# Will this change to a Trainium2 kernel pass its check?

The kernel runs 3 model parts in a row (gpt2xl, stablelm, starcoder3) on the 8 cores of one Trainium2 chip. It is written with Tile and Bass and kept as a source tree under src/, which a build step joins into one file. The check builds it, runs it in the instruction-level simulator with the race detector on, and compares the outputs with a reference. The source before the change passes.

## The change

~~~diff
--- a/src/schedule.py
+++ b/src/schedule.py
@@ -76,80 +76,88 @@
         up.run(m, s, 0, high, [(f,) for f in range(4)])
         mark = finish.run(m, s, (0, 1), low, c2.STATS, enter2.statistics(m, s))
         centred = enter2.centre(m, s, mark)
+        down2.residual(m, s, centred[0])
         up.run(m, s, 0, high, [(f,) for f in range(4, 7)])
         enter2.turn(m, s, centred, low[0])
     enter2.gather(m, x)
     exchanges.send_y0(m, x)
 def ahead(m, x):
     low, high = m.bank[0:4], m.bank[4:8]
-    block(m, x, 5, high)
-    block(m, x, 2, low, lambda s: project3.load(m, s))
+    block(m, x, 5, high, lambda s: project3.load(m, s))
     with section(m, "ahead") as s:
-        ready = ahead2.hidden(m, s, m.bank[4:7])
-        first = ahead2.down(m, s, 0, (m.bank[7], m.bank[0]), ready)
-        second = ahead2.down(m, s, 1, m.bank[1:3], ready)
+        zeros = down2.select(m, s, m.hidA, slice(0, 64))
+        ready = (*ahead2.hidden(m, s, m.bank[0:3]), zeros)
+        first = ahead2.down(m, s, 0, (m.bank[3], m.bank[4]), ready)
+        second = ahead2.down(m, s, 1, (m.bank[5], m.bank[6]), ready)
         first(s)
     enter3.gather_parts(m, x, 0)
     with section(m, "ahead_b") as s:
         second(s)
     enter3.gather_parts(m, x, 1)
-    block(m, x, 3, high, lambda s: enter3.selectors(m, s))
-    block(m, x, 4, low)
-    m.todo.add(hidden2.units(m, m.bank[5:8]) + down2.units(m, (m.bank[7], m.bank[5], m.bank[6])))
+    block(m, x, 2, low, lambda s: enter3.selectors(m, s))
+    m.todo.add(hidden2.units(m, m.bank[5:8]))
 def starcoder3_enter(m, x):
+    low, high = m.bank[0:4], m.bank[4:8]
     with section(m, "rows3") as s:
         mark = enter3.sums(m, s, m.bank[4])
-        weights(m, s, [(m.wo3, "starcoder3_w_o")])
         m.todo.fill(s)
         mark = enter3.spread(m, s, mark, m.bank[0])
         m.todo.fill(s)
         mark = enter3.centre(m, s, mark, m.bank[0])
         h3 = enter3.turn(m, s, mark, m.bank[1])
+        m.todo.fill(s)
         project3.run(m, s, h3, m.bank[2])
-def starcoder3_wait(m, x):
+        m.todo.flush(s)
     project3.scatter(m, x)
     down2.scatter_a(m, x)
+    block(m, x, 3, high)
+    block(m, x, 4, low)
+def starcoder3_attend(m, x):
+    past, new = m.bank[1:3], m.bank[3]
+    with section(m, "scores3") as s:
+        turned = rotary3.key(m, s)
+        q = rotary3.query(m, s, m.bank[0])
+        keys3.load(m, s, m.V3, "v_past", q)
+        weights(m, s, [(m.wo3, "starcoder3_w_o")])
+        m.todo.fill(s)
+        views, marks = scores3.past_scores(m, s, q, past)
+        m.todo.fill(s)
+        new_mark = scores3.new_scores(m, s, rotary3.key_columns(m, s, m.bank[4], turned), new)
+        m.todo.fill(s)
+        m.todo.flush(s)
+        m.act.tick(m.nc.scalar.activation(m.warm, m.minus_half, mybir.ActivationFunctionType.Exp))
+        s.last(m.act, m.warm, m.minus_half)
+    with section(m, "values3") as s:
+        down2.select(m, s, m.hid2, slice(64, 192))
+        mark = scores3.minus_max(m, s, views, marks, new_mark, new, past, m.bank[0])
+        warm.keep(m, s, m.bank[5], 3)
+        marks = scores3.exponentials(m, s, views, mark, new, past)
+        warm.keep(m, s, m.bank[5], 2)
+        values3.run(m, s, marks, m.bank[4], m.bank[0])
+    values3.gather(m, x)
     with section(m, "finish_b") as s:
         m.todo.fill(s, 2)
         finish.run(m, s, (2, 3, 4, 5), m.bank[0:4], c1.CHUNKS)
         m.todo.fill(s, 3)
     exchanges.gather_rest(m, x)
     exchanges.store_y0(m)
-    with section(m, "own3") as s:
-        enter3.own_columns(m, s)
-        m.stream.load(s, m.bo3w, [(m.bo3w, m.ins["starcoder3_b_o"][None, :].partition_broadcast(24))])
-        m.todo.fill(s, 3)
-def starcoder3_attend(m, x):
-    past, new = m.bank[1:3], m.bank[3]
-    with section(m, "scores3") as s:
-        turned = rotary3.key(m, s)
-        views, marks = scores3.past_scores(m, s, rotary3.query(m, s, m.bank[0]), past)
-        m.todo.fill(s)
-        new_mark = scores3.new_scores(m, s, rotary3.key_columns(m, s, m.bank[4], turned), new)
-        m.todo.flush(s)
-        m.act.tick(m.nc.scalar.activation(m.warm, m.minus_half, mybir.ActivationFunctionType.Exp))
-        s.last(m.act, m.warm, m.minus_half)
-        keys3.load(m, s, m.V3, "v_past", new_mark)
-    exchanges.store_rest(m)
-    with section(m, "values3") as s:
-        mark = scores3.minus_max(m, s, views, marks, new_mark, new, past, m.bank[0])
-        m.todo.fill(s)
-        marks = scores3.exponentials(m, s, views, mark, new, past)
-        m.todo.fill(s, 3)
-        values3.run(m, s, marks, m.bank[4], m.bank[0])
-        m.todo.flush(s)
-    values3.gather(m, x)
+def starcoder3_leave(m, x):
+    m.todo.add(down2.units(m, (m.bank[5], m.bank[6], m.bank[7])))
     for n in range(2):
+        with section(m, f"down2_{n}") as s:
+            if not n:
+                enter3.own_columns(m, s)
+                m.stream.load(s, m.bo3w, [(m.bo3w, m.ins["starcoder3_b_o"][None, :].partition_broadcast(24))])
+            m.todo.fill(s, 2)
+            m.todo.flush(s)
         down2.scatter_b(m, x, n)
-    with section(m, "warm3") as s:
-        warm.keep(m, s, m.bank[7], 8)
-def starcoder3_leave(m, x):
     with section(m, "output3") as s:
-        output3.run(m, s, m.bank[6])
+        output3.run(m, s, m.bank[4])
     output3.gather(m, x)
     with section(m, "finish2") as s:
         down2.finish(m, s, m.bank[0])
     down2.send(m, x)
+    exchanges.store_rest(m)
     output3.store(m)
     down2.store(m)
 def phase(m, sems, outs, *stages):
@@ -169,6 +177,6 @@
     phase(m, 3, m.h2T, gpt2xl_middle)
     gpt2xl_up(m)
     phase(m, 5, [*m.recv[0:2], m.h1T, m.y0all], gpt2xl_down)
-    phase(m, 8, [*m.recv[2:6], m.p16, m.p8], ahead, starcoder3_enter)
-    phase(m, 12, [m.recvA, m.recvB, m.q72, m.kn, m.vn, m.mixall, m.y0rest, m.y1a, m.y1b, m.y2], starcoder3_wait, starcoder3_attend, starcoder3_leave)
+    phase(m, 15, [*m.recv[2:6], m.p16, m.p8, m.q72, m.kn, m.vn, m.mixall, m.recvA, m.y0rest], ahead, starcoder3_enter, starcoder3_attend)
+    phase(m, 5, [m.recvB, m.y1a, m.y1b, m.y2], starcoder3_leave)
 
--- a/src/stablelm/ahead.py
+++ b/src/stablelm/ahead.py
@@ -1,7 +1,6 @@
 from concourse import mybir
 from src.common import flip, gemm
 from src.stablelm import config as c
-from src.stablelm.down import residual
 ACT = mybir.ActivationFunctionType
 ALU = mybir.AluOpType
 def tiles(m, s, weights, bank, first=0):
@@ -31,9 +30,8 @@
     s.last(m.dve, m.siluA, m.hidA, *(b.f32 for b in banks))
     return marks
 def down(m, s, n, banks, ready):
-    chains = [[(m.hidA[0:c.frows(f), f, :], m.wd2[0:c.frows(f), f, a:a + 512], 0) for f in range(c.FT)] + residual(m, slice(0, 64), a)
-              for a in (1024 * n, 1024 * n + 512)]
-    outs, mark = gemm.beside(m, s, c.NA, 512, banks, chains, ready[0], later={3: ready[1]})
+    chains = [[(m.hidA[0:c.drows(f), f, :], m.wd2[0:c.drows(f), f, a:a + 512]) for f in range(c.FT)] for a in (1024 * n, 1024 * n + 512)]
+    outs, mark = gemm.beside(m, s, c.NA, 512, banks, chains, ready[0], later={3: ready[1], 5: ready[2]})
     def follow(s):
         for g, line in enumerate((m.dve, m.act)):
             flip.copied(m, s, line, m.partA[n][:, 512 * g:512 * g + 512], outs[g], mark, banks[g])
--- a/src/stablelm/config.py
+++ b/src/stablelm/config.py
@@ -8,4 +8,6 @@
 STATS = [(0, 448), (448, 384), (832, 384), (1216, 384)]
 def frows(f):
     return min(128, FF - 128 * f)
+def drows(f):
+    return 128 if f < 5 else 96
 
--- a/src/stablelm/down.py
+++ b/src/stablelm/down.py
@@ -16,14 +16,20 @@
                 table[r, 16 + a, 64 + 16 * r + a] = 1
     t = m.nc.inline_tensor(table.astype(ml_dtypes.bfloat16), "t_selectors")
     m.stream.load(s, m.sel, [(m.sel[OWN, :], t[bass.ds(m.pid, 1)].rearrange("r p n -> (r p) n"))])
-def residual(m, cols, a):
-    sel, y, cut = m.sel[OWN, cols], m.y0[OWN, :], min(512, c.DIN - a)
-    return [(sel, y[:, a:a + cut], 0)] + ([(sel, y[:, 0:512 - cut], cut)] if cut < 512 else [])
+def residual(m, s, ready):
+    m.pool.wait(ready)
+    m.pool.tick(m.nc.gpsimd.tensor_copy(m.wd2[OWN, 5, 0:c.DIN], m.y0[OWN, :]))
+    m.pool.tick(m.nc.gpsimd.tensor_copy(m.wd2[OWN, 5, c.DIN:c.D], m.y0[OWN, 0:c.D - c.DIN]))
+    s.last(m.pool, m.wd2, m.y0)
+def select(m, s, hid, cols):
+    mark = m.pool.tick(m.nc.gpsimd.tensor_copy(hid[OWN, 5, :], m.sel[OWN, cols]))
+    s.last(m.pool, hid, m.sel)
+    return mark
 def chunk(m, n, bank, s):
     m.todo.flush(s)
     a, ps = 512 * n, bank.f32[:, 0:512]
-    pairs = [(m.hid2[0:c.frows(f), f, :], m.wd2[0:c.frows(f), f, a:a + 512], 0) for f in range(c.FT)]
-    mark = gemm.chain(m, s, ps, bank, pairs + residual(m, slice(64, 192), a), later={4: m.silu_free[0], 5: m.silu_free[1]})
+    pairs = [(m.hid2[0:c.drows(f), f, :], m.wd2[0:c.drows(f), f, a:a + 512]) for f in range(c.FT)]
+    mark = gemm.chain(m, s, ps, bank, pairs, later={4: m.silu_free[0], 5: m.silu_free[1]})
     return lambda s: flip.copied(m, s, (m.dve, m.act)[n % 2], m.part2[n // 2][:, a % 1024:a % 1024 + 512], ps, mark, bank)
 def units(m, banks):
     return [partial(chunk, m, n, banks[n % len(banks)]) for n in range(4)]
--- a/src/stablelm/plan.py
+++ b/src/stablelm/plan.py
@@ -11,15 +11,15 @@
     m.gained = p("gained", "E", 12288, [128, 256], F32)
     m.h1own = [p(f"h1own{j}", "G", 13952 + 512 * j, [128, c.KT, 16]) for j in range(2)]
     m.h1T = p("h1T", "E", 0, [128, 16, 256])
-    m.siluA = p("siluA", "F", 11136, [128, c.FT, c.NA], F32)
-    m.hidA = p("hidA", "B", 41504, [128, c.FT, c.NA])
+    m.siluA = p("siluA", "E", 8960, [128, c.FT, c.NA], F32)
+    m.hidA = p("hidA", "E", 8192, [128, c.FT, c.NA])
     m.partA = [p(f"partA{n}", "F", 2048 * n, [64, c.D // 2]) for n in range(2)]
     m.recvA = p("recvA", "F", 12672, [64, c.D])
-    m.hid2 = p("hid2", "G", 0, [128, c.FT, c.NB])
-    m.silu = [p(f"silu{i}", "G", 1536 + 512 * i, [128, c.NB], F32) for i in range(2)]
+    m.hid2 = p("hid2", "G", 5376, [128, c.FT, c.NB])
+    m.silu = [p(f"silu{i}", "G", 6912 + 512 * i, [128, c.NB], F32) for i in range(2)]
     m.part2 = [p(f"part2{n}", "B", 2048 * n, [128, 1024]) for n in range(2)]
-    m.recvB = p("recvB", "G", 2560, [128, c.D])
-    m.y1 = p("y1own", "G", 6656, [24, c.D])
+    m.recvB = p("recvB", "G", 0, [128, c.D])
+    m.y1 = p("y1own", "C", 0, [24, c.D])
     m.st2 = p("st2", "K", 1824, [96, 5, 6], F32)
     m.mv2 = p("mv2", "K", 2272, [96, 4], F32)
 
--- a/src/starcoder3/plan.py
+++ b/src/starcoder3/plan.py
@@ -4,10 +4,10 @@
     p = m.arena.place
     m.KT3 = p("KT3", "A", 24576, [128, c.PAIRS, c.NJ, 128])
     m.Kn = p("Kn", "E", 0, [128, c.PAIRS, c.NJ, 128])
-    m.V3 = p("V3", "E", 0, [128, c.PAIRS, c.NJ, 128])
+    m.V3 = p("V3", "B", 3584, [128, c.PAIRS, c.NJ, 128])
     m.w3 = p("w3", "B", 0, [128, c.KT, 448])
     m.w3s = p("w3s", "E", 13312, [128, 2, c.KT, 32])
-    m.b3w = p("b3w", "B", 42272, [24, 448])
+    m.b3w = p("b3w", "E", 10496, [24, 448])
     m.p16 = p("p16", "D", 12800, [128, c.DIN])
     m.p8 = p("p8", "D", 16896, [128, c.DIN // 2])
     m.wo3 = p("wo3", "B", 21504, [128, c.KT, 384])
@@ -32,28 +32,28 @@
     m.q72 = p("q72", "F", 16768, [72, 128], F32)
     m.kn = p("kn", "F", 17280, [3, 256], F32)
     m.vn = p("vn", "F", 18304, [3, 256], F32)
-    m.mixall = p("mixall", "B", 39936, [128, 8, 72])
-    m.y2 = p("y2", "E", 0, [24, 8, 384])
+    m.mixall = p("mixall", "B", 41504, [128, 8, 72])
+    m.y2 = p("y2", "E", 8192, [24, 8, 384])
+    m.turn = [p(f"turn{i}", "D", 13824 + 512 * i, [72, 128], F32) for i in range(2)]
+    m.turn += [p(f"turn{i}", "D", 12800 + i * 1024, [3, 256], F32) for i in (2, 3)]
+    m.qr = p("qr", "D", 16896, [72, 128])
+    m.kr = p("kr", "D", 17152, [3, 256])
+    m.vnb = p("vnb", "D", 17664, [3, 256])
+    m.kT3 = p("kT3", "D", 18176, [128, 2, 3])
+    m.qT3 = p("qT3", "D", 18208, [128, 72])
+    m.mx3 = [p(f"mx3{i}", "D", 18368 + 160 * i, [128, 72]) for i in range(3)]
+    m.P3 = p("P3", "G", 0, [128, c.NJ, c.NS])
+    m.pnew = p("pnew", "G", 1600, [3, 72])
+    m.mixT3 = p("mixT3", "G", 1760, [128, 72])
+    m.rs = p("rs", "G", 1920, [128, 72], F32)
+    m.snb = p("snb", "G", 2208, [3, 72])
+    m.diag = p("diag", "G", 2368, [72, 72])
+    m.neg72 = p("neg72", "G", 2528, [72, 1], F32)
     m.y3low = p("y3low", "H", 3712, [24, 384], F32)
-    m.y3 = p("y3", "D", 0, [24, 384])
-    m.x3own = p("x3own", "D", 1024, [24, 384])
-    m.turn = [p(f"turn{i}", "D", 6912 + 512 * i, [72, 128], F32) for i in range(2)]
-    m.turn += [p(f"turn{i}", "D", i * 1024, [3, 256], F32) for i in (2, 3)]
-    m.P3 = p("P3", "D", 4096, [128, c.NJ, c.NS])
-    m.pnew = p("pnew", "D", 5696, [3, 72])
-    m.mixT3 = p("mixT3", "D", 5856, [128, 72])
-    m.rs = p("rs", "D", 6016, [128, 72], F32)
-    m.vnb = p("vnb", "D", 6400, [3, 256])
-    m.qr = p("qr", "D", 7936, [72, 128])
-    m.kr = p("kr", "D", 9984, [3, 256])
-    m.qT3 = p("qT3", "D", 10496, [128, 72])
-    m.kT3 = p("kT3", "D", 10656, [128, 2, 3])
-    m.mx3 = [p(f"mx3{i}", "D", 10688 + 160 * i, [128, 72]) for i in range(3)]
-    m.snb = p("snb", "D", 11168, [3, 72])
-    m.diag = p("diag", "D", 11328, [72, 72])
-    m.neg72 = p("neg72", "D", 11488, [72, 1], F32)
-    m.bo3w = p("bo3w", "D", 11520, [24, 384])
-    m.mixc = p("mixc", "D", 14848, [128, 24, 24])
+    m.y3 = p("y3", "C", 4096, [24, 384])
+    m.x3own = p("x3own", "C", 4864, [24, 384])
+    m.bo3w = p("bo3w", "C", 5632, [24, 384])
+    m.mixc = p("mixc", "C", 6400, [128, 24, 24])
     m.cosb = p("cosb", "K", 3040, [72, 64])
     m.sinb = p("sinb", "K", 3168, [72, 64])
     m.ss = p("ss", "K", 3296, [72, 2, 64], F32)
~~~

## Review

The diff moves many tiles between the lettered regions of the arena, for example hidA and siluA to E, V3 to B and y1own to C, and shifts hid2 within G. Which tiles does src/stablelm/plan.py place, and at which region and byte offset?

~~~text
$ grep -rnE 'p\(f?"|arena|\.place\(' src/stablelm/plan.py
1:from src.common.arena import F32
4:    p = m.arena.place
5:    m.wg = p("wg", "C", 0, [128, c.KT, 640])
6:    m.wu = p("wu", "C", 20480, [128, c.KT, 640])
7:    m.wgu = p("wgu", "C", 40960, [128, c.KT, 128])
8:    m.wd2 = p("wd2", "A", 0, [128, c.FT, c.D])
9:    m.sel = p("sel", "G", 14976, [96, c.NA + c.NB])
10:    m.xhatl = p("xhatl", "E", 8192, [96, c.D])
11:    m.gained = p("gained", "E", 12288, [128, 256], F32)
12:    m.h1own = [p(f"h1own{j}", "G", 13952 + 512 * j, [128, c.KT, 16]) for j in range(2)]
13:    m.h1T = p("h1T", "E", 0, [128, 16, 256])
14:    m.siluA = p("siluA", "F", 11136, [128, c.FT, c.NA], F32)
15:    m.hidA = p("hidA", "B", 41504, [128, c.FT, c.NA])
16:    m.partA = [p(f"partA{n}", "F", 2048 * n, [64, c.D // 2]) for n in range(2)]
17:    m.recvA = p("recvA", "F", 12672, [64, c.D])
18:    m.hid2 = p("hid2", "G", 0, [128, c.FT, c.NB])
19:    m.silu = [p(f"silu{i}", "G", 1536 + 512 * i, [128, c.NB], F32) for i in range(2)]
20:    m.part2 = [p(f"part2{n}", "B", 2048 * n, [128, 1024]) for n in range(2)]
21:    m.recvB = p("recvB", "G", 2560, [128, c.D])
22:    m.y1 = p("y1own", "G", 6656, [24, c.D])
23:    m.st2 = p("st2", "K", 1824, [96, 5, 6], F32)
24:    m.mv2 = p("mv2", "K", 2272, [96, 4], F32)
~~~

Those lines give one plan: xhatl lies in E from 8192, where the diff now puts hidA, siluA and b3w, and wg opens C at 0, where it puts y1own. Which other tiles under src/ are placed in a region?

~~~text
$ grep -rnE ' p\(f?"|place\(|REGION|"[A-K]": |\bOWN =' src
src/main.py:23:    tables.place(m)
src/main.py:24:    plan1.place(m)
src/main.py:25:    plan2.place(m)
src/main.py:26:    plan3.place(m)
src/starcoder3/plan.py:3:def place(m):
src/starcoder3/plan.py:5:    m.KT3 = p("KT3", "A", 24576, [128, c.PAIRS, c.NJ, 128])
src/starcoder3/plan.py:6:    m.Kn = p("Kn", "E", 0, [128, c.PAIRS, c.NJ, 128])
src/starcoder3/plan.py:7:    m.V3 = p("V3", "E", 0, [128, c.PAIRS, c.NJ, 128])
src/starcoder3/plan.py:8:    m.w3 = p("w3", "B", 0, [128, c.KT, 448])
src/starcoder3/plan.py:9:    m.w3s = p("w3s", "E", 13312, [128, 2, c.KT, 32])
src/starcoder3/plan.py:10:    m.b3w = p("b3w", "B", 42272, [24, 448])
src/starcoder3/plan.py:11:    m.p16 = p("p16", "D", 12800, [128, c.DIN])
src/starcoder3/plan.py:12:    m.p8 = p("p8", "D", 16896, [128, c.DIN // 2])
src/starcoder3/plan.py:13:    m.wo3 = p("wo3", "B", 21504, [128, c.KT, 384])
src/starcoder3/plan.py:14:    m.gb3 = p("gb3", "K", 1408, [128, 12, 4])
src/starcoder3/plan.py:15:    m.stage3 = p("stage3", "H", 1024, [12, 512])
src/starcoder3/plan.py:16:    m.pick8 = p("pick8", "K", 3808, [128, 48])
src/starcoder3/plan.py:22:    m.x3 = p("x3", "D", 12800, [128, 512])
src/starcoder3/plan.py:23:    m.xhat3 = p("xhat3", "D", 13824, [128, 512])
src/starcoder3/plan.py:24:    m.gained3 = p("gained3", "D", 14848, [128, c.KT, 24], F32)
src/starcoder3/plan.py:25:    m.h3T = p("h3T", "D", 17152, [128, c.KT, 24])
src/starcoder3/plan.py:26:    m.spread = [p("spread0", "G", 13952, [128, 2, 128], F32), p("spread1", "D", 18944, [128, 2, 128], F32)]
src/starcoder3/plan.py:27:    m.st3 = p("st3", "K", 1952, [128, 6], F32)
src/starcoder3/plan.py:28:    m.mv3 = p("mv3", "K", 2272, [128, 4], F32)
src/starcoder3/plan.py:29:    m.q3 = p("q3", "B", 0, [24, 448], F32)
src/starcoder3/plan.py:30:    m.q3low = p("q3low", "B", 1792, [24, 448], F32)
src/starcoder3/plan.py:32:    m.q72 = p("q72", "F", 16768, [72, 128], F32)
src/starcoder3/plan.py:33:    m.kn = p("kn", "F", 17280, [3, 256], F32)
src/starcoder3/plan.py:34:    m.vn = p("vn", "F", 18304, [3, 256], F32)
src/starcoder3/plan.py:35:    m.mixall = p("mixall", "B", 39936, [128, 8, 72])
src/starcoder3/plan.py:36:    m.y2 = p("y2", "E", 0, [24, 8, 384])
src/starcoder3/plan.py:37:    m.y3low = p("y3low", "H", 3712, [24, 384], F32)
src/starcoder3/plan.py:38:    m.y3 = p("y3", "D", 0, [24, 384])
src/starcoder3/plan.py:39:    m.x3own = p("x3own", "D", 1024, [24, 384])
src/starcoder3/plan.py:42:    m.P3 = p("P3", "D", 4096, [128, c.NJ, c.NS])
src/starcoder3/plan.py:43:    m.pnew = p("pnew", "D", 5696, [3, 72])
src/starcoder3/plan.py:44:    m.mixT3 = p("mixT3", "D", 5856, [128, 72])
src/starcoder3/plan.py:45:    m.rs = p("rs", "D", 6016, [128, 72], F32)
src/starcoder3/plan.py:46:    m.vnb = p("vnb", "D", 6400, [3, 256])
src/starcoder3/plan.py:47:    m.qr = p("qr", "D", 7936, [72, 128])
(131 lines in all)
~~~

Which instructions surround the sections of the kernel in src/schedule.py, where the diff changes the order?

~~~text
$ cat -n src/schedule.py | sed -n '1,80p'
1	from concourse import mybir
2	from src.common import consts, exchange, warm
3	from src.common.lines import section
4	from src.common.stream import tiled
5	from src.gpt2xl import attention, down, exchanges, finish, front, head24, loads, norm2, pads, project, up, vectors
6	from src.gpt2xl import config as c1
7	from src.stablelm import ahead as ahead2
8	from src.stablelm import config as c2
9	from src.stablelm import down as down2
10	from src.stablelm import enter as enter2
11	from src.stablelm import hidden as hidden2
12	from src.starcoder3 import constants as constants3
13	from src.starcoder3 import enter as enter3
14	from src.starcoder3 import keys as keys3
15	from src.starcoder3 import output as output3
16	from src.starcoder3 import project as project3
17	from src.starcoder3 import rotary as rotary3
18	from src.starcoder3 import scores as scores3
19	from src.starcoder3 import values as values3
20	def weights(m, s, names, *after):
21	    for dst, name in names:
22	        m.stream.load(s, dst, tiled(dst, m.ins[name]), *after)
23	def prologue(m):
24	    front.start(m)
25	    vectors.first(m)
26	    consts.make(m)
27	    scratch = m.mixT.rearrange("p k t -> p (k t)")
28	    consts.pick(m, scratch[:, 0:128].rearrange("p (r a) -> p r a", r=8))
29	    constants3.pick8(m, scratch[:, 128:192].rearrange("p (r a) -> p r a", r=8))
30	    constants3.make(m)
31	    pads.first(m)
32	def gpt2xl_attention(m, x):
33	    head24.gather(m, x)
34	    state = ({}, {}, {})
35	    attention.run_a(m, state)
36	    exchanges.scatter_mix(m, x, 0)
37	    attention.run_b(m, state)
38	    exchanges.scatter_mix(m, x, 1)
39	    with section(m, "own") as s:
40	        project.residual(m, s)
41	        constants3.signed_sine(m, s)
42	    with section(m, "b_down") as s:
43	        loads.bias_down(m, s)
44	    with section(m, "head24") as s:
45	        head24.attend(m, s, m.bank[0:5])
46	def gpt2xl_middle(m, x):
47	    with section(m, "project") as s:
48	        mixT = project.turned(m, s, m.bank[0:2])
49	        keys3.load(m, s, m.Kn, "k_past", m.pe.mark())
50	        hidden2.gate_weights(m, s)
51	        pads.repeated(m, s)
52	        mark = project.multiply(m, s, mixT, m.bank[2:6])
53	        norm2.run(m, s, mark, m.bank[6:8] + m.bank[0:2])
54	    exchanges.gather_h2(m, x)
55	    with section(m, "keys") as s:
56	        norm2.with_bias(m, s)
57	        keys3.turn(m, s, m.bank[2:6])
58	def gpt2xl_up(m):
59	    def loads_of_the_next(mark):
60	        weights(m, s, [(m.wd2, "stablelm_w_down")], mark)
61	        hidden2.up_weights(m, s)
62	        down2.load_selectors(m, s)
63	    with section(m, "up1") as s:
64	        up.run(m, s, 1, m.bank[0:4], ((0, 1, 2, 3), (4, 5, 6)), loads_of_the_next)
65	def block(m, x, b, banks, before=None):
66	    with section(m, f"down{b}") as s:
67	        if before:
68	            before(s)
69	        down.run(m, s, b, banks)
70	    exchanges.scatter_part(m, x, b)
71	def gpt2xl_down(m, x):
72	    low, high = m.bank[0:4], m.bank[4:8]
73	    block(m, x, 0, high)
74	    block(m, x, 1, low)
75	    with section(m, "up0") as s:
76	        up.run(m, s, 0, high, [(f,) for f in range(4)])
77	        mark = finish.run(m, s, (0, 1), low, c2.STATS, enter2.statistics(m, s))
78	        centred = enter2.centre(m, s, mark)
79	        up.run(m, s, 0, high, [(f,) for f in range(4, 7)])
80	        enter2.turn(m, s, centred, low[0])
~~~

The grep reached the placements of src/starcoder3/plan.py up to line 47 and did not show the region sizes; src/schedule.py:20-80 shows wd2 loaded during up1. From the m.arena of src/stablelm/plan.py:4, which tiles does src/gpt2xl/plan.py place?

~~~text
$ grep -rnE ' p\(|range\(' src/gpt2xl/plan.py
5:    m.hT = [p(f"hT{h}", "D", h * 9984, [128, c.KT, c.HALF]) for h in range(2)]
9:    m.wqk = [p(f"wqk{i}", "E", 3328 * i, [128, c.KT, 128]) for i in range(3)]
10:    m.wv = p("wv", "E", 9984, [128, c.KT, 192])
11:    m.w24 = p("w24", "E", 14976, [128, c.KT, 192])
12:    m.xt = [p(f"xt{b}", "A", 3200 * b, [128, c.D]) for b in range(c.BLOCKS)]
13:    m.xhat = [p(f"centred{i}", "F", 3072 + 3200 * i, [128, c.D]) for i in range(3)]
14:    m.PT = [p(f"PT{i}", "F", 7680 + 4608 * i, [128, 6, c.HALF]) for i in range(2)]
15:    m.mix = [p(f"mix{h}", "F", 16896 + 1536 * h, [128, 3, 192]) for h in range(2)]
16:    m.mixown = p("mixown", "F", 0, [96, 8, 192])
17:    m.mixT = p("mixT", "F", 4096, [128, c.KT, 96])
18:    m.xhat2 = p("xhat2", "F", 7680, [96, c.D])
19:    m.h2own = p("h2own", "F", 10880, [128, 2, c.KT, 48])
20:    m.part = [p(f"part{i}", "F", 4736 + 3200 * i, [128, c.D]) for i in range(2)]
21:    m.QT = [p(f"QT{h}", "G", 2304 * h, [128, c.SLOTS, c.HALF]) for h in range(2)]
22:    m.KTr = [p(f"KTr{h}", "G", 4608 + 2304 * h, [128, c.SLOTS, c.HALF]) for h in range(2)]
23:    m.V = p("V", "G", 9216, [128, c.BLOCKS, c.SLOTS, 65])
24:    m.hid = [p(f"hid{h}", "G", 5376 * h, [128, 6, c.HALF]) for h in range(2)]
25:    m.hid6 = [p(f"hid6{h}", "G", 5376 * h + 4608, [128, c.HALF]) for h in range(2)]
26:    m.y0 = p("y0own", "G", 10752, [96, c.D])
27:    m.xres = p("xres", "H", 0, [96, c.D], F32)
28:    m.wo = p("wo", "A", 0, [128, c.KT, c.D])
29:    m.wup = p("wup", "B", 0, [128, c.KT, c.FF])
30:    m.wdn = p("wdn", "B", 21504, [128, 6, c.D])
31:    m.wdn6 = p("wdn6", "B", 40704, [128, 400])
32:    m.wup6 = p("wup6", "F", 13408, [128, c.KT, 128])
33:    m.rowd = p("rowd", "G", 10752, [96, c.D])
34:    m.stage1 = p("stage1", "H", 0, [26, 128])
35:    m.stage1b = p("stage1b", "H", 256, [3, 128])
36:    m.stage1c = p("stage1c", "H", 512, [33, 128])
40:    m.negm = p("negm", "K", 2432, [128, c.SLOTS, c.BLOCKS])
42:    m.bv = p("bv", "K", 2528, [128, 192])
45:    m.xown = p("xown", "C", 0, [96, c.D])
46:    m.rowb = p("rowb", "C", 3200, [96, c.D])
47:    m.hTown = p("hTown", "C", 6400, [128, c.KT, 96])
48:    m.b24 = p("b24", "C", 8896, [96, 192])
49:    m.qkv24 = p("qkv24", "C", 9280, [96, 192])
50:    m.kT24 = p("kT24", "C", 9664, [64, 96])
51:    m.tables = [p(f"table{i}", "C", 9856 + 3072 * i, [96, 768], F32) for i in range(2)]
52:    m.bounds = [p(f"bound{i}", "C", 16000 + 32 * i, [96, 1], F32) for i in range(4)]
53:    m.masks24 = [p(f"mask24{i}", "C", 16128 + 1536 * i, [96, 768]) for i in range(2)]
(48 lines in all)
~~~

The lines showed hid at G 5376 times h, hid6 at 5376 times h plus 4608, and y0own in G at 10752. Hazard one: hid2 and silu move to G 5376 to 7936, inside hid1, and todo.add precedes blocks 3 and 4 in the diff. Which half of hid does each block read in down.run?

~~~text
$ cat -n src/gpt2xl/down.py | sed -n '1,40p'
1	from src.common import flip
2	from src.gpt2xl import config as c
3	def run(m, s, b, banks):
4	    nc, at, hid, hid6 = m.nc, 128 * (c.place(b) % 3), m.hid[c.place(b) // 3], m.hid6[c.place(b) // 3]
5	    for n, (a, size) in enumerate(c.CHUNKS):
6	        m.pe.wait(*banks[n].freed)
7	        for f in range(6):
8	            nc.tensor.matmul(banks[n].f32[:, 0:size], hid[:, f, at:at + 128], m.wdn[:, f, a:a + size], start=f == 0, stop=False)
9	    marks = []
10	    for n, (a, size) in enumerate(c.CHUNKS):
11	        rows = slice(32 * n, 32 * n + 32)
12	        marks.append(m.pe.tick(nc.tensor.matmul(banks[n].f32[:, 0:size], hid6[rows, at:at + 128], m.wdn6[rows, :], start=False, stop=True,
13	                                                tile_position=(32 * n, 0))))
14	        s.last(m.pe, banks[n].f32)
15	    s.last(m.pe, hid, hid6, m.wdn, m.wdn6)
16	    for n, (a, size) in enumerate(c.CHUNKS):
17	        flip.copied(m, s, (m.dve, m.act)[n % 2], m.part[b % 2][:, a:a + size], banks[n].f32[:, 0:size], marks[n], banks[n])
~~~

Lines 3-17 showed that block b reads m.hid and m.hid6 at index c.place(b) // 3, so the number of the block alone does not show the half. Which order does c.place give?

~~~text
$ grep -rnE '^OWN|def place|^D, |^D =|^DIN|^FF|^KT|^FT|^NA|^NB|^HALF|^NJ|^NS|^PAIRS|^ORDER|return .*(b|order)|place\(|hidden2?\.units|REGIONS|frows|\bsel\b' src
src/main.py:23:    tables.place(m)
src/main.py:24:    plan1.place(m)
src/main.py:25:    plan2.place(m)
src/main.py:26:    plan3.place(m)
src/starcoder3/config.py:2:KT = 24
src/starcoder3/config.py:4:PAIRS, NJ = 6, 11
src/starcoder3/config.py:5:NS = 72
src/starcoder3/plan.py:3:def place(m):
src/schedule.py:98:    m.todo.add(hidden2.units(m, m.bank[5:8]) + down2.units(m, (m.bank[7], m.bank[5], m.bank[6])))
src/common/arena.py:28:    def place(self, name, zone, at, shape, dtype=BF16):
src/common/tables.py:3:def place(m):
src/build.py:14:NAME = (SRC / "NAME").read_text().strip()
src/build.py:20:    return SRC.parent / (module.replace(".", "/") + ".py")
src/build.py:47:        self.prefix = "" if name == "src.main" else name.removeprefix("src.").replace(".", "_") + "__"
src/build.py:177:        return any(x == b or (x not in seen and needs(x, b, seen)) for x in LOADED[a].strong - {a})
src/build.py:181:    def place(name):
src/build.py:186:                place(x)
src/build.py:191:            place(name)
src/build.py:195:        where.append((len(out), name.replace(".", "/") + ".py"))
src/gpt2xl/norm1.py:5:    return m.xown if b == 6 else m.xt[b], m.st[b % 2][0:n, :, :], m.mv[b % 2][0:n, :], m.xhat[b % 3][0:n, :]
src/gpt2xl/norm1.py:8:    return norm.scales(m, s, mv, c.EPS, norm.stats(m, s, x, c.CHUNKS, st, mv, (loaded, mv_free)), bias=False)[0]
src/gpt2xl/norm1.py:13:    return [lambda k, r, at=at: m.cols1[0:r, at + k:at + k + 1] for at in (gain, bias)]
src/gpt2xl/norm1.py:21:    return flip.scaled(m, s, ps, dst, gains, biases, cols, first=m.act), ps[-1][1]
src/gpt2xl/down.py:4:    nc, at, hid, hid6 = m.nc, 128 * (c.place(b) % 3), m.hid[c.place(b) // 3], m.hid6[c.place(b) // 3]
src/gpt2xl/config.py:3:KT = 13
src/gpt2xl/config.py:4:OWN = 16
src/gpt2xl/config.py:6:FF = 800
src/gpt2xl/config.py:7:FT = 7
src/gpt2xl/config.py:12:def place(b):
src/gpt2xl/config.py:13:    return (b - 2) % 6
src/gpt2xl/config.py:16:def frows(f):
src/gpt2xl/project.py:21:    return a, b, pad
src/gpt2xl/front.py:4:ORDER = ("S0 S1 C0 S2 T0 C1 S3 T1 V0 C2 S4 T2 v0 V1 C3 S5 T3 v1 V2 C4 A0 v2 T4 C5 S6 A1 T5 C6 A2 T6 "
src/gpt2xl/exchanges.py:4:        lo = 16 * c.place(3 * half + blocks[0])
src/gpt2xl/head24.py:13:    return flip.scaled(m, s, ps, lambda k: m.hTown[0:c.krows(k), k, :], gains, biases, cols, first=m.act)
src/gpt2xl/plan.py:3:def place(m):
src/gpt2xl/vectors.py:11:    return m.stream.load(s, m.bv, [(m.bv, own[None, :].partition_broadcast(128))])
src/gpt2xl/finish.py:7:    lo, n = 16 * c.place(blocks[0]), 16 * len(blocks)
src/gpt2xl/loads.py:5:    return m.stream.load(s, m.xt[b], [(m.xt[b], m.ins["gpt2xl_x"][128 * b:128 * b + 128, :])], by=by)
src/gpt2xl/loads.py:19:    parts = [(m.xown[16 * c.place(b):16 * c.place(b) + 16, :], m.ins["gpt2xl_x"][bass.ds(m.pid * 16 + 128 * b, 16), :]) for b in range(c.BLOCKS)]
(59 lines in all)
~~~

The lines gave c.place(b) as (b - 2) % 6, so blocks 0, 1 and 5 read hid1 and blocks 2, 3 and 4 read hid0; m.hid2 at G 5376 lies in hid1. What waits and silu slots do the hidden2.units use, named in the diff?

~~~text
$ cat -n src/stablelm/hidden.py | sed -n '1,60p'
1	from functools import partial
2	from concourse import mybir
3	from src.common import gemm
4	from src.common.stream import tiled
5	from src.stablelm import config as c
6	ACT = mybir.ActivationFunctionType
7	ALU = mybir.AluOpType
8	def gate_weights(m, s):
9	    m.stream.load(s, m.wg, tiled(m.wg, m.ins["stablelm_w_gate"][:, 0:640]))
10	def up_weights(m, s):
11	    g, u = m.ins["stablelm_w_gate"], m.ins["stablelm_w_up"]
12	    m.stream.load(s, m.wu, tiled(m.wu, u[:, 0:640]))
13	    m.stream.load(s, m.wgu, tiled(m.wgu[:, :, 0:64], g[:, 640:704]) + tiled(m.wgu[:, :, 64:128], u[:, 640:704]))
14	def units(m, banks):
15	    chains = [(f, up) for f in range(c.FT) for up in (False, True)][:2 * c.FT - 1]
16	    return [partial(chain, m, f, up, banks[n % len(banks)]) for n, (f, up) in enumerate(chains)]
17	def chain(m, f, up, bank, s):
18	    w, cols = (m.wgu, slice(0, 128)) if f == 5 else (m.wu if up else m.wg, slice(128 * f, 128 * f + 128))
19	    ps, tmp, r = bank.f32[:, 0:c.NB], m.silu[f % 2], c.frows(f)
20	    mark = gemm.chain(m, s, ps, bank, [(w[:, k, cols], m.h1T[:, 4:12, 16 * k:16 * k + 16]) for k in range(c.KT)])
21	    def follow(s):
22	        if not up:
23	            m.act.wait(mark, *m.silu_free[f % 2])
24	            m.silu_ready[f % 2] = m.act.tick(m.nc.scalar.activation(tmp[0:r, :], ps[0:r, :], ACT.Silu))
25	            bank.freed = (m.silu_ready[f % 2],)
26	            s.last(m.act, bank.f32, tmp)
27	        if up or f == 5:
28	            m.dve.wait(mark, m.silu_ready[f % 2])
29	            for here, there in ((slice(0, 64), slice(64, 128)), (slice(64, 128), slice(0, 64))):
30	                inst = m.nc.vector.tensor_tensor(m.hid2[0:r, f, there], tmp[0:r, here], ps[128 - r:128, here], ALU.mult)
31	            d = m.dve.tick(inst)
32	            bank.freed, m.silu_free[f % 2] = (d,), (d,)
33	            s.last(m.dve, bank.f32, tmp, m.hid2)
34	    return follow
~~~

Lines 18-33 showed that silu_free holds the mark of the vector engine, while the pool now writes rows OWN of hid2 in select, whose mark values3 drops. Hazard two: chunk may read hid2 before that copy. What does section, imported in src/schedule.py:3, do at entry and exit?

~~~text
$ cat -n src/common/lines.py | sed -n '1,80p'
1	from contextlib import contextmanager
2	class Line:
3	    def __init__(self, m, name, engine, step=1):
4	        self.name, self.e, self.sem, self.step = name, engine, m.tc.alloc_semaphore("line_" + name), step
5	        self.n, self.seen, self.part = 0, {}, None
6	    def tick(self, inst):
7	        inst.then_inc(self.sem, self.step)
8	        self.n += self.step
9	        return self, self.n, self.part
10	    def wait(self, *marks):
11	        for mark in marks:
12	            if mark is None or mark[2] != self.part or self.seen.get(mark[0].name, 0) >= mark[1]:
13	                continue
14	            self.seen[mark[0].name] = mark[1]
15	            self.e.wait_ge(mark[0].sem, mark[1])
16	    def mark(self):
17	        return self, self.n, self.part
18	    def settle(self):
19	        self.wait(self.mark())
20	class Section:
21	    def __init__(self, m, serial):
22	        self.m, self.ends, self.serial = m, {}, serial
23	    def last(self, line, *tensors):
24	        for t in tensors:
25	            name = t.tensor.name
26	            self.ends.setdefault(name, [self.m.arena.whole[name], {}])[1][line.name] = (line, line.n)
27	    def fill(self, done):
28	        for t, by in self.ends.values():
29	            for line, n in by.values():
30	                done.setdefault((line.sem, n), []).append(t)
31	        for line in self.m.lines:
32	            if line.n:
33	                done.setdefault((line.sem, line.n), [])
34	@contextmanager
35	def section(m, name):
36	    done, s = {}, Section(m, m.sections)
37	    m.sections += 1
38	    for line in m.lines:
39	        line.n, line.seen, line.part = 0, {}, s.serial
40	    with m.tc.tile_critical(name=name, done=done):
41	        yield s
42	        s.fill(done)
43	def make(m):
44	    nc = m.nc
45	    m.sections = 0
46	    m.pe, m.act, m.dve, m.pool, m.sp = (
47	        Line(m, n, e) for n, e in (("pe", nc.tensor), ("act", nc.scalar), ("dve", nc.vector), ("pool", nc.gpsimd), ("sp", nc.sync)))
48	    m.lines = [m.pe, m.act, m.dve, m.pool, m.sp]
~~~

Lines 9-42 showed line counts starting at 0 in each section, marks of another section being skipped, and tile use handed to tile_critical through done; its entry waits were not shown. Hazard three is the two phase counts, hazard four the early opened outputs: who receives and sends them?

~~~text
$ grep -rnE 'm\.(recv|recvA|recvB|y0rest|y0all|y1a|y1b|mixall|q72|y2)\b|def (phase|send|scatter|gather|fill|flush|add)|x\.[a-z]+\(|silu_free =|residual\(|pads\.' src
src/starcoder3/output.py:6:        src = m.mixall.rearrange("p c (g t x) -> p g x c t", g=2, t=3)[:, g]
src/starcoder3/output.py:8:    s.last(m.dve, m.mixall, m.mixc)
src/starcoder3/output.py:13:def gather(m, x):
src/starcoder3/output.py:14:    x.gather(m.y2, m.y3, "R t n -> S t R n")
src/starcoder3/output.py:16:    m.nc.sync.dma_start(m.outs[2], m.y2.rearrange("t r n -> t (r n)"))
src/starcoder3/values.py:25:def gather(m, x):
src/starcoder3/values.py:26:    x.gather(m.mixall, m.mixT3, "R p n -> S p R n")
src/starcoder3/project.py:20:def scatter(m, x):
src/starcoder3/project.py:21:    x.scatter(m.q72, m.q3[:, 0:384].rearrange("t (h e) -> t h e", h=3), "R (S t) h e -> S (R t h) e")
src/starcoder3/project.py:22:    x.scatter(m.kn, m.q3[:, 384:416], "R (S t) n -> S t (R n)")
src/starcoder3/project.py:23:    x.scatter(m.vn, m.q3[:, 416:448], "R (S t) n -> S t (R n)")
src/starcoder3/plan.py:32:    m.q72 = p("q72", "F", 16768, [72, 128], F32)
src/starcoder3/plan.py:35:    m.mixall = p("mixall", "B", 39936, [128, 8, 72])
src/starcoder3/plan.py:36:    m.y2 = p("y2", "E", 0, [24, 8, 384])
src/starcoder3/enter.py:6:def gather_parts(m, x, n):
src/starcoder3/enter.py:7:    x.gather(m.p16[:, 1024 * n:1024 * n + 1024], m.partA[n][1:33:2, :], "R p n -> S (R p) n")
src/starcoder3/enter.py:8:    x.gather(m.p8[64 * n:64 * n + 64, :], m.partA[n][33:49:2, :], "R p n -> S (R p) n")
src/starcoder3/rotary.py:16:    q = turned(m, s, m.dve, halves(m.qr), halves(m.q72), 72, m.turn[0:2])
src/schedule.py:31:    pads.first(m)
src/schedule.py:40:        project.residual(m, s)
src/schedule.py:51:        pads.repeated(m, s)
src/schedule.py:155:def phase(m, sems, outs, *stages):
src/schedule.py:171:    phase(m, 5, [*m.recv[0:2], m.h1T, m.y0all], gpt2xl_down)
src/schedule.py:172:    phase(m, 8, [*m.recv[2:6], m.p16, m.p8], ahead, starcoder3_enter)
src/schedule.py:173:    phase(m, 12, [m.recvA, m.recvB, m.q72, m.kn, m.vn, m.mixall, m.y0rest, m.y1a, m.y1b, m.y2], starcoder3_wait, starcoder3_attend, starcoder3_leave)
src/common/backlog.py:5:    def add(self, units):
src/common/backlog.py:7:    def fill(self, s, n=1):
src/common/backlog.py:12:    def flush(self, s):
src/common/lines.py:27:    def fill(self, done):
src/common/tables.py:17:    m.y0all = m.nc.dram_tensor("y0all", [8, 32, 1600], BF16)[:, :, :]
src/common/tables.py:18:    m.y0rest = m.nc.dram_tensor("y0rest", [512, 1600], BF16)[:, :]
src/common/tables.py:19:    m.y1a, m.y1b = (m.nc.dram_tensor(f"y1{n}", [rows, 2048], BF16)[:, :] for n, rows in (("a", 64), ("b", 128)))
src/common/exchange.py:10:    def gather(self, out, src, pattern, **sizes):
src/common/exchange.py:14:    def scatter(self, out, src, pattern, **sizes):
src/build.py:146:        lines = [x.encode() for x in self.text.rstrip("\n").split("\n")]
src/build.py:152:        return [x.decode() for x in lines]
src/gpt2xl/project.py:5:def residual(m, s):
src/gpt2xl/front.py:15:        x.append(loads.x(m, s, 3))
src/gpt2xl/front.py:17:        x.append(loads.x(m, s, 4))
src/gpt2xl/front.py:19:        x.append(loads.x(m, s, 5))
(78 lines in all)
~~~

The lines placed y0rest, y0all, y1a and y1b in DRAM, and showed one gather each for p16 and p8 per part and three scatters for q72, kn and vn; the total counts are not shown. Hazard five: down2.residual waits on centred[0]. Which mark is that, and does it cover every write of y0?

~~~text
$ cat -n src/stablelm/enter.py | sed -n '1,50p'
1	from concourse import mybir
2	from src.common import norm
3	from src.stablelm import config as c
4	ALU = mybir.AluOpType
5	OWN = slice(64, 96)
6	def statistics(m, s):
7	    def after(n, a, size, mark):
8	        m.dve.wait(mark)
9	        mark = m.dve.tick(m.nc.vector.bn_stats(m.st2[OWN, n, :], m.y0[OWN, a:a + size]))
10	        s.last(m.dve, m.st2, m.y0)
11	        return mark
12	    return after
13	def centre(m, s, mark):
14	    st, mv, out, y = m.st2[OWN, :, :], m.mv2[OWN, :], m.xhatl[OWN, :], m.y0[OWN, :]
15	    root, mark = norm.scales(m, s, mv, c.EPS, norm.aggregate(m, s, st, mv, 4, mark, again=1))
16	    return (norm.centred(m, s, m.dve, out[:, 0:1600], y, mv, root),
17	            norm.centred(m, s, m.act, out[:, 1600:2048], y[:, 0:448], mv, mark))
18	def turn(m, s, ready, bank):
19	    nc = m.nc
20	    ps = bank.bf16[:, 0:512]
21	    m.pe.wait(*ready, *bank.freed)
22	    for k in range(c.KT):
23	        inst = nc.tensor.transpose(ps[:, 32 * k:32 * k + 32], m.xhatl[OWN, 128 * k:128 * k + 128], m.ident[OWN, OWN])
24	    mark = m.pe.tick(inst)
25	    s.last(m.pe, m.xhatl, m.ident, bank.f32)
26	    gain, bias = (m.cols2[:, a:a + 16].unsqueeze(2).to_broadcast([128, 16, 16]) for a in (0, 16))
27	    for j in range(2):
28	        part = ps.rearrange("p (k j a) -> p j k a", k=16, j=2)[:, j]
29	        tmp = m.gained.rearrange("p (k a) -> p k a", k=16)
30	        m.dve.wait(mark)
31	        mark = m.dve.tick(nc.vector.tensor_tensor(tmp, part, gain, ALU.mult))
32	        m.dve.wait(mark)
33	        mark = m.dve.tick(nc.vector.tensor_tensor(m.h1own[j], tmp, bias, ALU.add))
34	        s.last(m.dve, m.h1own[j])
35	    bank.freed = (mark,)
36	    s.last(m.dve, m.gained, m.cols2, bank.f32)
37	def gather(m, x):
38	    for j in range(2):
39	        x.gather(m.h1T[:, 8 * j:8 * j + 8, :], m.h1own[j].rearrange("p k a -> p (k a)"), "R p f -> S p R f")
~~~

Lines 5-17 closed hazard five as to the mark: OWN is rows 64 to 96, and centred[0] follows on the vector engine the statistics, which wait on each column write. Hazard six: chains now carry two elements and a later wait at 5. How does src/common/gemm.py, called from the diff, unpack them?

~~~text
$ cat -n src/common/gemm.py | sed -n '1,60p'
1	from concourse import mybir
2	def chain(m, s, out, bank, pairs, *ready, later=None):
3	    m.pe.wait(*ready, *bank.freed)
4	    n = len(pairs)
5	    for k, (lhsT, rhs, *at) in enumerate(pairs):
6	        m.pe.wait(*(later or {}).get(k, ()))
7	        to = out[:, at[0]:at[0] + rhs.shape[-1]] if at else out
8	        inst = m.nc.tensor.matmul(to, lhsT, rhs, start=k == 0, stop=k == n - 1)
9	    mark = m.pe.tick(inst)
10	    _listed(m, s, [bank], pairs)
11	    return mark
12	def _listed(m, s, banks, pairs):
13	    seen = set()
14	    for t in (*(bank.f32 for bank in banks), *(t for pair in pairs for t in pair[:2])):
15	        if t.tensor.name not in seen:
16	            seen.add(t.tensor.name)
17	            s.last(m.pe, t)
18	def twins(m, s, rows, cols, bank, pairs, *ready, later=None):
19	    parts = [bank.f32[a:a + rows, 0:cols] for a in (0, 64)]
20	    m.pe.wait(*ready, *bank.freed)
21	    n = len(pairs)
22	    for k, (lhsT, rhs) in enumerate(pairs):
23	        m.pe.wait((later or {}).get(k))
24	        inst = m.nc.tensor.matmul(parts[k % 2], lhsT, rhs, start=k < 2, stop=k >= n - 2, tile_position=(0, 64 * (k % 2)))
25	    mark = m.pe.tick(inst)
26	    _listed(m, s, [bank], pairs)
27	    return parts, mark
28	def beside(m, s, rows, cols, banks, chains, *ready, later=None):
29	    outs = [bank.f32[a:a + rows, 0:cols] for bank, a in zip(banks, (0, 64))]
30	    m.pe.wait(*ready, *banks[0].freed, *banks[1].freed)
31	    for k in range(max(map(len, chains))):
32	        m.pe.wait((later or {}).get(k))
33	        for g in range(2):
34	            for lhsT, rhs, *at in chains[g][k:k + 1]:
35	                a = at[0] if at else 0
36	                inst = m.nc.tensor.matmul(outs[g][:, a:a + rhs.shape[-1]], lhsT, rhs, start=k == 0, stop=k == len(chains[g]) - 1,
37	                                          tile_position=(lhsT.start_partition(), 64 * g))
38	    mark = m.pe.tick(inst)
39	    _listed(m, s, banks, [*chains[0], *chains[1]])
40	    return outs, mark
41	def summed(m, s, out, low, high, tmp, mark, bank):
42	    m.act.wait(mark)
43	    a = m.act.tick(m.nc.scalar.copy(tmp, low))
44	    m.dve.wait(a)
45	    d = m.dve.tick(m.nc.vector.tensor_tensor(out, tmp, high, mybir.AluOpType.add))
46	    bank.freed = (a, d)
47	    s.last(m.act, tmp, bank.f32)
48	    s.last(m.dve, out, tmp, bank.f32)
~~~

Lines 5-12 and 31-37 closed hazard six for unpacking: the offset is optional and later.get(k) is waited at index k. Hazard seven: select copies rows OWN of hidA before ahead2.hidden fills it, and ready[2] must be that mark. Which rows does hidden write, and how many marks return?

~~~text
$ cat -n src/stablelm/ahead.py | sed -n '1,50p'
1	from concourse import mybir
2	from src.common import flip, gemm
3	from src.stablelm import config as c
4	from src.stablelm.down import residual
5	ACT = mybir.ActivationFunctionType
6	ALU = mybir.AluOpType
7	def tiles(m, s, weights, bank, first=0):
8	    for f, w in enumerate(weights, first):
9	        for k in range(c.KT):
10	            inst = m.nc.tensor.matmul(bank.f32[:, c.NA * f:c.NA * f + c.NA], w[:, k, :], m.h1T[:, 0:4, 16 * k:16 * k + 16],
11	                                      start=k == 0, stop=k == c.KT - 1)
12	    return m.pe.tick(inst)
13	def hidden(m, s, banks):
14	    act, dve, cols = m.nc.scalar, m.nc.vector, [slice(128 * f, 128 * f + 128) for f in range(5)]
15	    gates, *ups = (bank.f32[:, 0:384].rearrange("p (f t) -> p f t", t=c.NA) for bank in banks)
16	    m.pe.wait(*banks[0].freed, *banks[1].freed, *banks[2].freed)
17	    ready = tiles(m, s, [m.wg[:, :, a] for a in cols] + [m.wgu], banks[0])
18	    m.act.wait(ready)
19	    act.activation(m.siluA[:, 0:5, :], gates[:, 0:5, :], ACT.Silu)
20	    a = m.act.tick(act.activation(m.siluA[0:64, 5, :], gates[0:64, 5, :], ACT.Silu))
21	    m.dve.wait(a, ready)
22	    dve.tensor_tensor(m.hidA[0:64, 5, :], m.siluA[0:64, 5, :], gates[64:128, 5, :], ALU.mult)
23	    marks = []
24	    for lo, hi, bank, up in ((0, 3, banks[1], ups[0]), (3, 5, banks[2], ups[1])):
25	        m.dve.wait(tiles(m, s, [m.wu[:, :, a] for a in cols[lo:hi]], bank, lo))
26	        marks.append(m.dve.tick(dve.tensor_tensor(m.hidA[:, lo:hi, :], m.siluA[:, lo:hi, :], up[:, lo:hi, :], ALU.mult)))
27	        bank.freed = (marks[-1],)
28	    banks[0].freed = (a, marks[0])
29	    s.last(m.pe, m.h1T, m.wg, m.wu, m.wgu, *(b.f32 for b in banks))
30	    s.last(m.act, m.siluA, banks[0].f32)
31	    s.last(m.dve, m.siluA, m.hidA, *(b.f32 for b in banks))
32	    return marks
33	def down(m, s, n, banks, ready):
34	    chains = [[(m.hidA[0:c.frows(f), f, :], m.wd2[0:c.frows(f), f, a:a + 512], 0) for f in range(c.FT)] + residual(m, slice(0, 64), a)
35	              for a in (1024 * n, 1024 * n + 512)]
36	    outs, mark = gemm.beside(m, s, c.NA, 512, banks, chains, ready[0], later={3: ready[1]})
37	    def follow(s):
38	        for g, line in enumerate((m.dve, m.act)):
39	            flip.copied(m, s, line, m.partA[n][:, 512 * g:512 * g + 512], outs[g], mark, banks[g])
40	    return follow
~~~

Lines 15-32 closed hazard seven: hidden writes rows 0 to 63 of index 5 and returns two marks, so ready[2] is the mark of select. Still open are hazard four, the totals of phases 15 and 5, the entry waits of tile_critical, and the backlog code. Does the check agree that the changed kernel is sound?

## Verdict

1. The change copies y0 into rows 64 to 95 of wd2, index 5, and selector columns of sel into the same rows of hidA and hid2, moves tiles, runs block 2 after section ahead_b and blocks 3 and 4 after section rows3, and moves the boundary between the last two phases. 2. Overwrite of hid: hid2 and silu now lie in G 5376 to 7936, inside hid1. c.place is (b - 2) % 6 and down.run divides by 3, so blocks 0, 1 and 5 read hid1. The hidden2 units are queued after block 5, and blocks 2, 3 and 4 read hid0, below 5376. 3. V3 in B starts at 3584, where q3low ends (1792 + 448 * 4). 4. The residual waits on centred[0], which follows the statistics of y0 on the vector engine. Rows OWN are 64 to 95. 5. Select on hidA touches rows disjoint from hidden's 0 to 63; hidden returns two marks, so ready[2] is the mark of select and is waited at index 5. 6. Select on hid2 drops its mark, but s.last lists it and the readers are in later sections. That the entry of a section waits is likely, not read. This weighs most and likely holds. 7. gemm takes pairs without offset. 8. Open: the phase totals; old 8 + 12 and new 15 + 5 both make 20, which likely matches. The backlog count and the entry waits also stay open. No line read shows a fault, so passing is likeliest.

Forecast: passes.

## The check

~~~text
tile_stack_gpt2xl_stablelm_starcoder3.py: 46 modules, 1825 lines
Relative error of output 0 in the simulator: 3.959e-03
Relative error of output 1 in the simulator: 5.808e-03
Relative error of output 2 in the simulator: 6.412e-03
1 passed
~~~

## What the pass rests on

The check passed, which leaves open which guard carries it. The copy on the pool engine into rows 64 to 95 of hidA has one visible tie to the matmuls of the same section, the wait at index 5 in src/stablelm/ahead.py. Does the check fail without that wait?

In section ahead, select copies the selector rows into hidA index 5 on the pool engine, and the matmuls of ahead2.down read those 32 rows there. The mark ready[2], waited at index 5, orders the copy before the read; ready[0] and ready[1] are marks of the vector engine, whose waits in hidden name no mark of the pool. The copy is early, so its bytes are likely there in time, but without the wait nothing orders the two accesses and the race detector should report them.

~~~diff
--- a/src/stablelm/ahead.py
+++ b/src/stablelm/ahead.py
@@ -31,7 +31,7 @@
     return marks
 def down(m, s, n, banks, ready):
     chains = [[(m.hidA[0:c.drows(f), f, :], m.wd2[0:c.drows(f), f, a:a + 512]) for f in range(c.FT)] for a in (1024 * n, 1024 * n + 512)]
-    outs, mark = gemm.beside(m, s, c.NA, 512, banks, chains, ready[0], later={3: ready[1], 5: ready[2]})
+    outs, mark = gemm.beside(m, s, c.NA, 512, banks, chains, ready[0], later={3: ready[1]})
     def follow(s):
         for g, line in enumerate((m.dve, m.act)):
             flip.copied(m, s, line, m.partA[n][:, 512 * g:512 * g + 512], outs[g], mark, banks[g])
~~~

The build should succeed and the simulator should stop with a data race (RaceCondition) on hidA, between the write by the pool engine in select and a matmul of ahead2.down on the tensor engine.

~~~text
tile_stack_gpt2xl_stablelm_starcoder3.py: 46 modules, 1825 lines
E   concourse.bass_interp.WorkerRaceCondition: Worker process crashed during simulation: 1 (exit code 1), 2 (exit code 1), 3 (exit code 1), 4 (exit code 1), 5 (exit code 1), 6 (exit code 1), 7 (exit code 1), 8 (exit code 1)
E   Worker 4 raised bass_rust.RaceCondition: Single-core race (core 3)
E   READ(timed_kernel/hidA_203) without proper synchronization with prior op WRITE(timed_kernel/hidA_203) which is Pool instruction #69, but this READ is only synchronized with Pool instructions through #66.
E   Prior Instruction I-2633 :  PL TensorCopy wait:S[line_pe]>=167 out=[dt.bfloat16@timed_kernel/hidA_203_set+24896:[[384, 32], [1, 64]]] in=[dt.bfloat16@timed_kernel/sel_196_set+12288:[[192, 32], [1, 64]]]  update:S[line_pool]++1 layer=timed_kernel
E   Current Instruction I-2832 :  PE Matmult out=[dt.float32@bank3_set:[[512, 64], [1, 512]]] in=[dt.bfloat16@timed_kernel/wd2_195_set+10240:[[12288, 96], [1, 512]], dt.bfloat16@timed_kernel/hidA_203_set+320:[[384, 96], [1, 64]]] start_tensor_calc=False stop_tensor_calc=True tile_size=(128, 64) tile_position=(0, 0)  layer=timed_kernel
E   Prior WRITE AP: PhysicalAccessPattern(ap=[[384, 32], [1, 64]], offset=24896, dtype=dt.bfloat16, dynamic_ap_info=None, memref='timed_kernel/hidA_203', memsetref='timed_kernel/hidA_203_set', shape_register=None, bass_ap=None)
E   Current READ AP: PhysicalAccessPattern(ap=[[384, 96], [1, 64]], offset=320, dtype=dt.bfloat16, dynamic_ap_info=None, memref='timed_kernel/hidA_203', memsetref='timed_kernel/hidA_203_set', shape_register=None, bass_ap=None)
E   Shadow view of prior WRITE:1522
E   Shadow view of current READ:1717
E   Prior Instruction Traceback:
E     File "test_sim_stack_gpt2xl_stablelm_starcoder3.py", line 1161, in test_tile_stack_gpt2xl_stablelm_starcoder3
E       _rtest()
E     File "test_sim_stack_gpt2xl_stablelm_starcoder3.py", line 867, in test_tile_stack_gpt2xl_stablelm_starcoder3
E       _ret = tile_stack_gpt2xl_stablelm_starcoder3_kernel(tc, ins, outs)
E     File "src/main.py:30, in tile_stack_gpt2xl_stablelm_starcoder3_kernel
E       schedule__run(m)
E     File "src/schedule.py:180, in schedule__run
E       schedule__phase(m, 15, [*m.recv[2:6], m.p16, m.p8, m.q72, m.kn, m.vn, m.mixall, m.recvA, m.y0rest], schedule__ahead, schedule__starcoder3_enter, schedule__starcoder3_attend)
E     File "src/schedule.py:167, in schedule__phase
E       stage(m, x)
E     File "src/schedule.py:88, in schedule__ahead
E       zeros = stablelm_down__select(m, s, m.hidA, slice(0, 64))
E     File "src/stablelm/down.py:25, in stablelm_down__select
E       mark = m.pool.tick(m.nc.gpsimd.tensor_copy(hid[stablelm_down__OWN, 5, :], m.sel[stablelm_down__OWN, cols]))
E   Current Instruction Traceback:
E     File "test_sim_stack_gpt2xl_stablelm_starcoder3.py", line 1161, in test_tile_stack_gpt2xl_stablelm_starcoder3
E       _rtest()
E     File "test_sim_stack_gpt2xl_stablelm_starcoder3.py", line 867, in test_tile_stack_gpt2xl_stablelm_starcoder3
E       _ret = tile_stack_gpt2xl_stablelm_starcoder3_kernel(tc, ins, outs)
E     File "src/main.py:30, in tile_stack_gpt2xl_stablelm_starcoder3_kernel
E       schedule__run(m)
E     File "src/schedule.py:180, in schedule__run
E       schedule__phase(m, 15, [*m.recv[2:6], m.p16, m.p8, m.q72, m.kn, m.vn, m.mixall, m.recvA, m.y0rest], schedule__ahead, schedule__starcoder3_enter, schedule__starcoder3_attend)
E     File "src/schedule.py:167, in schedule__phase
E       stage(m, x)
E     File "src/schedule.py:90, in schedule__ahead
E       first = stablelm_ahead__down(m, s, 0, (m.bank[3], m.bank[4]), ready)
E     File "src/stablelm/ahead.py:34, in stablelm_ahead__down
E       outs, mark = common_gemm__beside(m, s, stablelm_config__NA, 512, banks, chains, ready[0], later={3: ready[1]})
E     File "src/common/gemm.py:36, in common_gemm__beside
E       inst = m.nc.tensor.matmul(outs[g][:, a:a + rhs.shape[-1]], lhsT, rhs, start=k == 0, stop=k == len(chains[g]) - 1,
E   caused by RuntimeError: in instruction I-2832: OpDebugInfo(OpDebugInfoData { op_name: None, tensorizer_id: None, filename: Some("tile_stack_gpt2xl_stablelm_starcoder3.py"), lineno: Some(443), bass_funcname: Some("common_gemm__beside"), kernel_name: Some("test_tile_stack_gpt2xl_stablelm_starcoder3:timed_kernel"), 
E   (The other workers' errors are in this exception's `raised`, and on stderr.)
1 failed
~~~

## Why

In section ahead, select in src/stablelm/down.py copies columns of sel into rows 64 to 95 of hidA, index 5, on the pool engine; hidden in src/stablelm/ahead.py writes rows 0 to 63 there on the vector engine. The matmuls of down read both, and ready[2], waited at index 5, is the pool's mark. With that wait the check passed; without it the race detector raised RaceCondition on hidA, the PE Matmult being synchronized with Pool only through #66, not #69. The runs isolate this wait alone: the placements, the moved blocks and phase boundary, and the select on hid2 passed together. In these runs the reads of hidA held where the tensor engine waited on marks of each engine that wrote it in that section, and failed where the pool's was missing.

Read before the verdict: src/schedule.py:1-80, src/gpt2xl/down.py:1-40, src/stablelm/hidden.py:1-60, src/common/lines.py:1-80, src/stablelm/enter.py:1-50, src/common/gemm.py:1-60, src/stablelm/ahead.py:1-50.
